# Will this change to a Trainium2 kernel pass its check?

The kernel runs 3 model parts in a row (unet, rnnt, qwen05) on the 8 cores of one Trainium2 chip. It is written with Tile and Bass and kept as a source tree under src/, which a build step joins into one file. The check builds it, runs it in the instruction-level simulator with the race detector on, and compares the outputs with a reference. The source before the change passes.

## The change

~~~diff
--- a/src/common/attend.py
+++ b/src/common/attend.py
@@ -18,7 +18,26 @@
     def fillers(bank, count):
         for _ in range(count):
             nc.tensor.matmul(bank, lhsT=k.c.ident[:], rhs=fill[0][:, 0:512], start=True, stop=True)
+    def shape(n):
+        it, ps, rows = items[n], scores[n % len(scores)], items[n].q.shape[1]
+        return it, ps, rows, it.shape, soft[0:rows, n, :], ps[0:rows, 0 : it.shape[0], 0 : it.shape[1]]
+    def score(n):
+        it, ps, rows, (_, width), _, _ = shape(n)
+        for x, (b, first, keys) in enumerate(it.keys):
+            more = it.masked and x == len(it.keys) - 1
+            mm = nc.tensor.matmul(ps[0:rows, b, first : first + keys.shape[1]], lhsT=it.q, rhs=keys, start=True, stop=not more)
+        if it.masked:
+            mm = nc.tensor.matmul(ps[:, 0, width - 128 : width], lhsT=k.c.ident[:], rhs=mask, start=False, stop=True)
+        scored[n] = s.pe.up(mm)
+    ahead = min(total, len(scores))
+    score(0)
     for step in range(total + lag + 1):
+        n = step
+        if n < total:
+            _, _, _, _, w, view = shape(n)
+            s.dve.wait(s.pe, scored[n])
+            peaks[n] = s.dve.up(nc.vector.tensor_reduce(out=w[:, 0:1], in_=view, axis=AX.XY, op=ALU.max, negate=True))
+        beside(s, step, False)
         n = step - lag
         if 0 <= n < total:
             it, bank, rows = items[n], banks(turns[n % 2]), items[n].q.shape[1]
@@ -36,26 +55,19 @@
             copied[n] = line, line.up(copy(pt[n % 2][:, 0 : tiles * rows], turn.view(bank, 128, tiles * rows)))
             if fill:
                 fillers(scores[n % len(scores)][:, 0, :], fill[1])
+            if n + ahead < total:
+                score(n + ahead)
         n = step
         if n < total:
-            it, ps, rows = items[n], scores[n % len(scores)], items[n].q.shape[1]
-            (count, width), w = it.shape, soft[0:rows, n, :]
-            view = ps[0:rows, 0:count, 0:width]
-            for x, (b, first, keys) in enumerate(it.keys):
-                more = it.masked and x == len(it.keys) - 1
-                mm = nc.tensor.matmul(ps[0:rows, b, first : first + keys.shape[1]], lhsT=it.q, rhs=keys, start=True, stop=not more)
-            if it.masked:
-                mm = nc.tensor.matmul(ps[:, 0, width - 128 : width], lhsT=k.c.ident[:], rhs=mask, start=False, stop=True)
-            scored[n] = s.pe.up(mm)
-            s.dve.wait(s.pe, scored[n])
-            peaks[n] = s.dve.up(nc.vector.tensor_reduce(out=w[:, 0:1], in_=view, axis=AX.XY, op=ALU.max, negate=True))
-            beside(s, step, False)
+            _, _, rows, (count, width), w, view = shape(n)
             s.act.wait(s.dve, peaks[n])
             if n >= len(p):
                 s.act.wait(s.pe, turned[n - len(p)])
             out = p[n % len(p)][0:rows, 0 : width * count].rearrange("p (b c) -> p b c", c=width)
             exps[n] = s.act.up(nc.scalar.activation(out=out, in_=view, func=ACTF.Exp, bias=w[:, 0:1], scale=1.0, accum_out=w[:, 1:2]))
         beside(s, step, True)
+        if step + 1 < ahead:
+            score(step + 1)
         n = step - lag - 1
         if n >= 0:
             it, rows = items[n], items[n].q.shape[1]
--- a/src/common/stream.py
+++ b/src/common/stream.py
@@ -1,7 +1,7 @@
 from typing import NamedTuple
 from src.common.arena import BYTES
 RING = 4
-PIECE = 340_000
+PIECE = 250_000
 class Load(NamedTuple):
     tensor: object
     out: object
--- a/src/qwen05/config.py
+++ b/src/qwen05/config.py
@@ -9,9 +9,9 @@
 HID = 608
 HT = ((0, 128), (128, 128), (256, 128), (384, 128), (512, 96))
 EPS = 1e-6
-FILL = 10
-STEP_FILL = (1, 3)
-WARM = (3, 6, 2, 0)
+FILL = 6
+STEP_FILL = (1, 2)
+WARM = (0, 6, 2, 0)
 ROW, MIX, PART, LANES = 0, 1, 2, 4
 OUT = 8
 FIRST = 640
--- a/src/qwen05/heads.py
+++ b/src/qwen05/heads.py
@@ -33,7 +33,7 @@
                 norm.step(s, steps[step, late])
         scores = [k.arena.pairs[x][:, b : b + 1, :] for x in (0, 3) for b in range(2)]
         fill = (self.w.v[:].rearrange("p t c -> p (t c)"), *cf.STEP_FILL)
-        done = attend.run(k, s, self.items(), p.p, p.pt, h.soft, p.mask[:], scores, (4, 5), (2, 0), 0, 4, lambda n: n > 1, fill, beside)
+        done = attend.run(k, s, self.items(), p.p, p.pt, h.soft, p.mask[:], scores, (4, 5), (2, 0), 0, 3, lambda n: n > 1, fill, beside)
         for t in range(2):
             s.finished(s.dve, done[3 - 2 * t], h.mix[t])
     def send(self):
--- a/src/qwen05/tables.py
+++ b/src/qwen05/tables.py
@@ -26,14 +26,14 @@
         for i in (0, 2):
             s.dve.up(v.tensor_scalar_mul(p.cols[:, i : i + 1], p.cols[:, i : i + 1], 0.125))
 def angles(k, p):
-    nc, v, psum = k.nc, k.nc.vector, k.arena.over(5, 6)
+    nc, v, psum = k.nc, k.nc.vector, k.arena.over(6)
     dve = [*p.angles, *p.angles4, p.cos, p.sin, *psum]
     with order.section(k, pe=[k.c.ident, *p.angles4, *psum], dve=dve) as s:
         for n, (src, wide, out, signs) in enumerate(((p.angles[0], p.angles4[0], p.cos, (1, 1)), (p.angles[1], p.angles4[1], p.sin, (-1, 1)))):
             for b in range(4):
                 count = s.dve.up(v.tensor_scalar_mul(wide[:, :, b, :], src[:], float(signs[b % 2])))
             s.pe.wait(s.dve, count)
-            ps = k.arena.banks(5 + n).bitcast(BF16)
+            ps = k.arena.banks(6 + n).bitcast(BF16)
             for i in range(4):
                 mm = nc.tensor.transpose(ps[:, i * 128 : i * 128 + 128], wide[:, i, :, :].rearrange("p b c -> p (b c)"), k.c.ident[:])
             s.dve.wait(s.pe, s.pe.up(mm))
--- a/src/schedule.py
+++ b/src/schedule.py
@@ -19,27 +19,25 @@
     send, beside = k.stream.send, k.stream.beside
     def in_unet(stage):
         if stage == "conv1":
-            send(unet_load.second(k, u) + [by_sp] + rnnt_load.w_in(k, r, 0, 1))
+            send(unet_load.second(k, u) + [by_sp] + rnnt_load.w_in(k, r, 1, 2))
             beside(values + rnnt_load.first(k, r))
             qwen_tables.fixed(k, q)
         elif stage == "norm3":
             rnnt_layer.prepare(k, r)
         elif stage == "conv2":
-            send(rnnt_load.w_in(k, r, 1, 3))
+            send(rnnt_load.w_in(k, r, 2, 5))
             beside(qwen_load.vectors(k, q))
         elif stage == "heads":
-            send(rnnt_load.second(k, r)[:1] + unet_load.fourth(k, u) + rnnt_load.w_in(k, r, 3, 5))
+            send(unet_load.fourth(k, u) + rnnt_load.second(k, r)[:1])
         elif stage == "residual":
-            k.stream.early = 2
             send(rnnt_load.second(k, r)[1:] + rnnt_load.third(k, r))
-            k.stream.early = 0
     def ahead():
         calls = rnnt_layer.ahead(k, r)
+        qwen_tables.angles(k, q)
         gates.append(k.stream.opened)
         return calls, [r.w_back, r.state0, *k.arena.over(4)]
     def in_qwen(i, stage):
         if stage == "start":
-            qwen_tables.angles(k, q)
             fill.run(k, k.arena.pairs[2], r.w_in, qwen_config.FILL)
         elif i == 0 and stage == "project b":
             send(qwen_load.up(k, w[0], 0))
@@ -55,7 +53,7 @@
         elif i == 1 and stage == "up a":
             send(qwen_load.down(k, w[1], 1))
     with tc.manual_schedule(), k.x.open(u.shared + q.shared):
-        send(unet_load.first(k, u))
+        send(unet_load.first(k, u) + rnnt_load.w_in(k, r, 0, 1))
         beside(unet_load.rows(k, u)[1])
         by_sp, alike, values = unet_load.third(k, u)
         beside(alike)
--- a/src/unet/config.py
+++ b/src/unet/config.py
@@ -6,8 +6,8 @@
 HEAD = 64
 LAST = 512
 MINE = 96
-STEP_FILL = (1, 2)
-FILL = (6, 5, 3)
+STEP_FILL = (1, 1)
+FILL = (2, 3, 2)
 RESID, MIX, ROWS = 10, 5, 3
 SPLIT = (4, 6)
 GAINS = ("g_r1", "b_r1", "b_c1c", "time", "g_r2", "b_r2", "b_c2c", "g_at", "b_at", "b_o")
--- a/src/unet/heads.py
+++ b/src/unet/heads.py
@@ -15,15 +15,8 @@
     parts["act"] += [p.soft, *p.p, *p.pt]
     parts["dve"] += [p.soft, *p.pt, p.last]
     with order.section(k, **parts) as s:
-        q, keys = project.emit(k, s, p)
-        ready = s.act.n, s.dve.n
-        def beside(s, step, late):
-            if late and step == 0:
-                s.pe.wait(s.act, ready[0])
-                s.pe.wait(s.dve, ready[1])
-        s.pe.wait(s.act, q)
-        s.pe.wait(s.dve, keys)
-        counts = attend.run(k, s, items(p), p.p, p.pt, p.soft, None, [k.arena.pairs[n] for n in (0, 3, 2)], (2, 3), (2, 3), 448, 3, fill=(p.every[0][0], *cf.STEP_FILL), beside=beside)
+        beside = project.emit(k, s, p)
+        counts = attend.run(k, s, items(p), p.p, p.pt, p.soft, None, [k.arena.pairs[n] for n in (0, 3, 2)], (2, 3), (2, 3), 448, 2, fill=(p.every[0][0], *cf.STEP_FILL), beside=beside)
         for t in range(6):
             s.finished(s.dve, counts[t], p.mix[t])
     k.x.scatter([(cf.MIX, p.mixes[16 * t : 16 * t + 16, :, :], p.mix[t][:]) for t in range(6)], "R (S s) d -> S s R d")
--- a/src/unet/project.py
+++ b/src/unet/project.py
@@ -12,41 +12,63 @@
 def uses(k, p):
     banks, every = k.arena.over(), p.every[0]
     return dict(
-        pe=[p.qrows, k.c.ident, p.wqk, p.wk2, p.wq2, p.wv, p.mine, *every, *banks], act=[*banks, p.q, p.q2, p.k2, p.bq8, p.qcols],
+        pe=[p.qrows, k.c.ident, p.wqk, p.wk2, p.wq2, p.wv, p.mine, *every, *banks], act=[*banks, p.q, p.q2, p.k2, p.v, p.bq8, p.qcols],
         dve=[*banks, p.k, p.v, p.qcols, p.bq8, p.bv], pool=[p.mine, *every])
 def emit(k, s, p):
-    nc, v, pairs, every = k.nc, k.nc.vector, k.arena.pairs, p.every[0]
+    nc, v, pairs, every, tiles = k.nc, k.nc.vector, k.arena.pairs, p.every[0], range(cf.KT)
     turned = columns.to_columns(k, s, p.qcols[:], [p.qrows[:]], 2)
     s.dve.wait(s.dve, turned)
     v.tensor_scalar_mul(p.bq8[0:64, 0:1], p.qcols[0:64, 0:1], 0.125)
     s.act.wait(s.dve, s.dve.up(v.tensor_scalar_mul(p.bq8[:, 1:2], p.qcols[:, 2:3], 0.125)))
     own_positions(k, s, p, every)
-    for t in range(cf.KT):
-        for w, pair in ((p.wqk, pairs[0]), (p.wk2, pairs[3])):
-            for b in range(2):
-                mm = nc.tensor.matmul(pair[:, b, 0 : cf.HALF], lhsT=w[:, t, :], rhs=every[t][:, b * cf.HALF : (b + 1) * cf.HALF], start=t == 0, stop=t == cf.KT - 1)
-                if pair is pairs[0] and t == b == 0:
-                    k.stream.open(mm)
-            if t == cf.KT - 1:
-                s.pe.up(mm)
-    own, both = s.pe.n - 1, s.pe.n
+    def product(pair, w, t):
+        for b in range(2):
+            mm = nc.tensor.matmul(pair[:, b, 0 : cf.HALF], lhsT=w[:, t, :], rhs=every[t][:, b * cf.HALF : (b + 1) * cf.HALF], start=t == 0, stop=t == cf.KT - 1)
+            if pair is pairs[0] and t == b == 0:
+                k.stream.open(mm)
+        return mm
+    def value(b, t):
+        for r in range(2):
+            at = (2 * b + r) * 128
+            out = k.arena.banks(3 + b)[:, r * 192 : r * 192 + 192]
+            mm = nc.tensor.matmul(out, lhsT=every[t][:, at : at + 128], rhs=p.wv[:, t, :], start=t == r == 0, stop=t == cf.KT - 1, skip_group_check=True)
+        return mm
+    for t in tiles:
+        own = product(pairs[0], p.wqk, t)
+        if t == cf.KT - 1:
+            own = s.pe.up(own)
+        both = product(pairs[3], p.wk2, t)
+        if t < 2:
+            for b in range(3):
+                value(b, t)
+    both = s.pe.up(both)
+    for t in (2, 3):
+        for b in range(3):
+            value(b, t)
     s.act.wait(s.pe, own)
-    q = s.act.up(nc.scalar.activation(out=p.q[:].rearrange(TWO, b=2), in_=pairs[0][0:64, :, 0 : cf.HALF], func=ACTF.Identity, scale=0.125, bias=p.bq8[0:64, 0:1]))
     s.dve.wait(s.pe, own)
-    keys = s.dve.up(v.tensor_scalar(out=p.k[:].rearrange(TWO, b=2), in0=pairs[0][64:128, :, 0 : cf.HALF], scalar1=p.qcols[64:128, 0:1], scalar2=None, op0=ALU.add))
+    s.pe.wait(s.act, s.act.up(nc.scalar.activation(out=p.q[:].rearrange(TWO, b=2), in_=pairs[0][0:64, :, 0 : cf.HALF], func=ACTF.Identity, scale=0.125, bias=p.bq8[0:64, 0:1])))
+    s.pe.wait(s.dve, s.dve.up(v.tensor_scalar(out=p.k[:].rearrange(TWO, b=2), in0=pairs[0][64:128, :, 0 : cf.HALF], scalar1=p.qcols[64:128, 0:1], scalar2=None, op0=ALU.add)))
     s.act.wait(s.pe, both)
     s.act.up(nc.scalar.activation(out=p.k2[:].rearrange(TWO, b=2), in_=pairs[3][:, :, 0 : cf.HALF], func=ACTF.Identity, scale=1.0, bias=p.qcols[:, 1:2]))
-    for b in range(3):
-        ps = k.arena.banks(3 + b)
-        for r in range(2):
-            at = (2 * b + r) * 128
-            mm = matmul.accumulate(k, ps[:, r * 192 : r * 192 + 192], ((every[t][:, at : at + 128], p.wv[:, t, :]) for t in range(cf.KT)))
-        s.dve.wait(s.pe, s.pe.up(mm))
-        s.dve.up(v.tensor_copy(p.v[:, 2 * b : 2 * b + 2, :], ps[:, 0 : cf.HALF].rearrange("p (r c) -> p r c", r=2)))
-    ps = k.arena.banks(2)[:, 0 : cf.MINE]
-    s.pe.wait(s.pool, s.pool.n)
-    s.pe.wait(s.dve, turned)
-    s.act.wait(s.pe, s.pe.up(matmul.accumulate(k, ps, ((p.wq2[:, t, :], p.mine[:, t, :]) for t in range(cf.KT)))))
-    s.act.up(nc.scalar.activation(out=p.q2[:], in_=ps, func=ACTF.Identity, scale=0.125, bias=p.bq8[:, 1:2]))
-    return q, keys
+    alone = s.act.n
+    copied = []
+    def copy(line, copy, b):
+        copied.append((line, line.up(copy(p.v[:, 2 * b : 2 * b + 2, :], k.arena.banks(3 + b)[:, 0 : cf.HALF].rearrange("p (r c) -> p r c", r=2)))))
+    def beside(s, step, late):
+        if step == 0 and not late:
+            for b in (2, 0, 1):
+                line = s.dve if b == 1 else s.act
+                line.wait(s.pe, s.pe.up(value(b, cf.KT - 1)))
+                copy(line, v.tensor_copy if b == 1 else nc.scalar.copy, b)
+            ps = k.arena.banks(2)[:, 0 : cf.MINE]
+            s.pe.wait(s.pool, s.pool.n)
+            s.pe.wait(s.dve, turned)
+            s.act.wait(s.pe, s.pe.up(matmul.accumulate(k, ps, ((p.wq2[:, t, :], p.mine[:, t, :]) for t in tiles))))
+            s.act.up(nc.scalar.activation(out=p.q2[:], in_=ps, func=ACTF.Identity, scale=0.125, bias=p.bq8[:, 1:2]))
+            s.pe.wait(s.act, alone)
+        elif step == 1 and late:
+            for line, n in copied:
+                s.pe.wait(line, n)
+    return beside
 
~~~

## Review

The diff moves scoring ahead in attend.run, splits the value projection in project.emit and moves qwen_tables.angles. This first look reads src/common/attend.py, the first hunk's file, from its top. Which waits ordered the score banks, soft, p and pt before the change, and what does each step of the loop wait on?

~~~text
$ cat -n src/common/attend.py | sed -n '1,80p'
1	from typing import NamedTuple
2	from concourse import mybir
3	from src.common import matmul
4	from src.common import turn
5	ALU, ACTF, AX = mybir.AluOpType, mybir.ActivationFunctionType, mybir.AxisListType
6	class Item(NamedTuple):
7	    q: object
8	    keys: list
9	    shape: tuple
10	    masked: bool
11	    values: list
12	    bias: object
13	    out: object
14	def run(k, s, items, p, pt, soft, mask, scores, turns, outs, at, lag, by_act=lambda n: n % 3 != 1, fill=None, beside=lambda s, step, late: None):
15	    nc, banks = k.nc, k.arena.banks
16	    total = len(items)
17	    scored, peaks, exps, turned, copied, inverse, mixed, done = ([None] * total for _ in range(8))
18	    def fillers(bank, count):
19	        for _ in range(count):
20	            nc.tensor.matmul(bank, lhsT=k.c.ident[:], rhs=fill[0][:, 0:512], start=True, stop=True)
21	    for step in range(total + lag + 1):
22	        n = step - lag
23	        if 0 <= n < total:
24	            it, bank, rows = items[n], banks(turns[n % 2]), items[n].q.shape[1]
25	            tiles, w = len(it.values), soft[0:rows, n, :]
26	            if n == 0 and fill:
27	                fillers(banks(turns[1]), fill[2])
28	            if n >= 2 and turns == outs:
29	                s.pe.wait(s.dve, done[n - 2])
30	            s.pe.wait(s.act, exps[n])
31	            turned[n] = s.pe.up(turn.blocks(k, bank, [p[n % len(p)][0:rows, r * 128 : r * 128 + 128] for r in range(tiles)], rows))
32	            s.dve.wait(s.act, exps[n])
33	            inverse[n] = s.dve.up(nc.vector.reciprocal(w[:, 2:3], w[:, 1:2]))
34	            line, copy = (s.act, nc.scalar.copy) if by_act(n) else (s.dve, nc.vector.tensor_copy)
35	            line.wait(s.pe, turned[n])
36	            copied[n] = line, line.up(copy(pt[n % 2][:, 0 : tiles * rows], turn.view(bank, 128, tiles * rows)))
37	            if fill:
38	                fillers(scores[n % len(scores)][:, 0, :], fill[1])
39	        n = step
40	        if n < total:
41	            it, ps, rows = items[n], scores[n % len(scores)], items[n].q.shape[1]
42	            (count, width), w = it.shape, soft[0:rows, n, :]
43	            view = ps[0:rows, 0:count, 0:width]
44	            for x, (b, first, keys) in enumerate(it.keys):
45	                more = it.masked and x == len(it.keys) - 1
46	                mm = nc.tensor.matmul(ps[0:rows, b, first : first + keys.shape[1]], lhsT=it.q, rhs=keys, start=True, stop=not more)
47	            if it.masked:
48	                mm = nc.tensor.matmul(ps[:, 0, width - 128 : width], lhsT=k.c.ident[:], rhs=mask, start=False, stop=True)
49	            scored[n] = s.pe.up(mm)
50	            s.dve.wait(s.pe, scored[n])
51	            peaks[n] = s.dve.up(nc.vector.tensor_reduce(out=w[:, 0:1], in_=view, axis=AX.XY, op=ALU.max, negate=True))
52	            beside(s, step, False)
53	            s.act.wait(s.dve, peaks[n])
54	            if n >= len(p):
55	                s.act.wait(s.pe, turned[n - len(p)])
56	            out = p[n % len(p)][0:rows, 0 : width * count].rearrange("p (b c) -> p b c", c=width)
57	            exps[n] = s.act.up(nc.scalar.activation(out=out, in_=view, func=ACTF.Exp, bias=w[:, 0:1], scale=1.0, accum_out=w[:, 1:2]))
58	        beside(s, step, True)
59	        n = step - lag - 1
60	        if n >= 0:
61	            it, rows = items[n], items[n].q.shape[1]
62	            ps, w = banks(outs[n % 2])[0:rows, at : at + 64], soft[0:rows, n, :]
63	            if n >= 2 and turns != outs:
64	                s.pe.wait(s.dve, done[n - 2])
65	            s.pe.wait(*copied[n])
66	            mixed[n] = s.pe.up(matmul.accumulate(k, ps, ((pt[n % 2][:, r * rows : r * rows + rows], v) for r, v in enumerate(it.values))))
67	            s.dve.wait(s.pe, mixed[n])
68	            s.dve.wait(s.dve, inverse[n])
69	            done[n] = s.dve.up(nc.vector.scalar_tensor_tensor(out=it.out, in0=ps, scalar=w[:, 2:3], in1=it.bias, op0=ALU.mult, op1=ALU.add))
70	    return done
~~~

attend.py showed scores reuse guarded by s.pe.wait on exps[n] at line 30 before the fillers at 38 and the scores at 44, with lag a parameter of run. The diff moves the waits of the projection into project.emit. Which order and waits does src/unet/project.py give pairs 0 and 3, banks 2 to 5, p.v and p.q2 before the change?

~~~text
$ cat -n src/unet/project.py | sed -n '1,60p'
1	from concourse import bass, mybir
2	from src.common import columns
3	from src.common import matmul
4	from src.unet import config as cf
5	ALU, ACTF = mybir.AluOpType, mybir.ActivationFunctionType
6	TWO = "p (b c) -> p b c"
7	def own_positions(k, s, p, every):
8	    pid = k.nc.gpsimd.partition_id()
9	    for t in range(cf.KT):
10	        src = every[t][:].rearrange("p (n r s) -> p n r s", r=8, s=16)[:, :, bass.ds(pid, 1), :]
11	        s.pool.up(k.nc.gpsimd.tensor_copy(p.mine[:, t, :].rearrange("p (n r s) -> p n r s", r=1, s=16), src))
12	def uses(k, p):
13	    banks, every = k.arena.over(), p.every[0]
14	    return dict(
15	        pe=[p.qrows, k.c.ident, p.wqk, p.wk2, p.wq2, p.wv, p.mine, *every, *banks], act=[*banks, p.q, p.q2, p.k2, p.bq8, p.qcols],
16	        dve=[*banks, p.k, p.v, p.qcols, p.bq8, p.bv], pool=[p.mine, *every])
17	def emit(k, s, p):
18	    nc, v, pairs, every = k.nc, k.nc.vector, k.arena.pairs, p.every[0]
19	    turned = columns.to_columns(k, s, p.qcols[:], [p.qrows[:]], 2)
20	    s.dve.wait(s.dve, turned)
21	    v.tensor_scalar_mul(p.bq8[0:64, 0:1], p.qcols[0:64, 0:1], 0.125)
22	    s.act.wait(s.dve, s.dve.up(v.tensor_scalar_mul(p.bq8[:, 1:2], p.qcols[:, 2:3], 0.125)))
23	    own_positions(k, s, p, every)
24	    for t in range(cf.KT):
25	        for w, pair in ((p.wqk, pairs[0]), (p.wk2, pairs[3])):
26	            for b in range(2):
27	                mm = nc.tensor.matmul(pair[:, b, 0 : cf.HALF], lhsT=w[:, t, :], rhs=every[t][:, b * cf.HALF : (b + 1) * cf.HALF], start=t == 0, stop=t == cf.KT - 1)
28	                if pair is pairs[0] and t == b == 0:
29	                    k.stream.open(mm)
30	            if t == cf.KT - 1:
31	                s.pe.up(mm)
32	    own, both = s.pe.n - 1, s.pe.n
33	    s.act.wait(s.pe, own)
34	    q = s.act.up(nc.scalar.activation(out=p.q[:].rearrange(TWO, b=2), in_=pairs[0][0:64, :, 0 : cf.HALF], func=ACTF.Identity, scale=0.125, bias=p.bq8[0:64, 0:1]))
35	    s.dve.wait(s.pe, own)
36	    keys = s.dve.up(v.tensor_scalar(out=p.k[:].rearrange(TWO, b=2), in0=pairs[0][64:128, :, 0 : cf.HALF], scalar1=p.qcols[64:128, 0:1], scalar2=None, op0=ALU.add))
37	    s.act.wait(s.pe, both)
38	    s.act.up(nc.scalar.activation(out=p.k2[:].rearrange(TWO, b=2), in_=pairs[3][:, :, 0 : cf.HALF], func=ACTF.Identity, scale=1.0, bias=p.qcols[:, 1:2]))
39	    for b in range(3):
40	        ps = k.arena.banks(3 + b)
41	        for r in range(2):
42	            at = (2 * b + r) * 128
43	            mm = matmul.accumulate(k, ps[:, r * 192 : r * 192 + 192], ((every[t][:, at : at + 128], p.wv[:, t, :]) for t in range(cf.KT)))
44	        s.dve.wait(s.pe, s.pe.up(mm))
45	        s.dve.up(v.tensor_copy(p.v[:, 2 * b : 2 * b + 2, :], ps[:, 0 : cf.HALF].rearrange("p (r c) -> p r c", r=2)))
46	    ps = k.arena.banks(2)[:, 0 : cf.MINE]
47	    s.pe.wait(s.pool, s.pool.n)
48	    s.pe.wait(s.dve, turned)
49	    s.act.wait(s.pe, s.pe.up(matmul.accumulate(k, ps, ((p.wq2[:, t, :], p.mine[:, t, :]) for t in range(cf.KT)))))
50	    s.act.up(nc.scalar.activation(out=p.q2[:], in_=ps, func=ACTF.Identity, scale=0.125, bias=p.bq8[:, 1:2]))
51	    return q, keys
~~~

project.py lines 34-50 showed p.q2 written last on ACT from bank 2, after p.k2, with the values copied at 45; the new copies on ACT would precede p.q2. One open hazard is a score that reads p.q2 or p.k2 too early. From src/unet/heads.py of the diff: which items use p.q2, p.k2 and p.v, and what section covers them?

~~~text
$ cat -n src/unet/heads.py | sed -n '1,50p'
1	from src.common import attend
2	from src.common import order
3	from src.unet import config as cf
4	from src.unet import project
5	def item(p, q, keys, first, out):
6	    halves = [(b, 0, keys[:, b * cf.HALF : (b + 1) * cf.HALF]) for b in range(2)]
7	    return attend.Item(q=q, keys=halves, shape=(2, cf.HALF), masked=False, values=[p.v[:, r, first : first + cf.HEAD] for r in range(6)], bias=p.bv[0 : q.shape[1], first : first + cf.HEAD], out=out)
8	def items(p):
9	    own = [item(p, p.q[:, t * 128 : t * 128 + 128], p.k, 0, p.mix[t][:]) for t in range(6)]
10	    rows = [slice(j * cf.HEAD, (j + 1) * cf.HEAD) for j in range(2)]
11	    return own + [item(p, p.q2[x, :], p.k2[x, :], cf.HEAD * (j + 1), p.last[:, x]) for j, x in enumerate(rows)]
12	def run(k, p):
13	    parts = project.uses(k, p)
14	    parts["pe"] += [p.q, p.k, p.q2, p.k2, p.v, *p.p, *p.pt]
15	    parts["act"] += [p.soft, *p.p, *p.pt]
16	    parts["dve"] += [p.soft, *p.pt, p.last]
17	    with order.section(k, **parts) as s:
18	        q, keys = project.emit(k, s, p)
19	        ready = s.act.n, s.dve.n
20	        def beside(s, step, late):
21	            if late and step == 0:
22	                s.pe.wait(s.act, ready[0])
23	                s.pe.wait(s.dve, ready[1])
24	        s.pe.wait(s.act, q)
25	        s.pe.wait(s.dve, keys)
26	        counts = attend.run(k, s, items(p), p.p, p.pt, p.soft, None, [k.arena.pairs[n] for n in (0, 3, 2)], (2, 3), (2, 3), 448, 3, fill=(p.every[0][0], *cf.STEP_FILL), beside=beside)
27	        for t in range(6):
28	            s.finished(s.dve, counts[t], p.mix[t])
29	    k.x.scatter([(cf.MIX, p.mixes[16 * t : 16 * t + 16, :, :], p.mix[t][:]) for t in range(6)], "R (S s) d -> S s R d")
~~~

heads.py lines 9-11 showed items 0 to 5 reading p.q and p.k, items 6 and 7 reading p.q2 and p.k2; score 6 would follow the wait on exps[3]. Open next: attend's other callers and who places w_in. Where do attend.run callers, w_in, angles, stream.early and to_columns appear in src?

~~~text
$ grep -rnE 'attend\.run|w_in\b|angles|\.early|def to_columns|\bPIECE\b|stream\.opened|\bp\.cos\b' src
src/qwen05/tables.py:28:def angles(k, p):
src/qwen05/tables.py:30:    dve = [*p.angles, *p.angles4, p.cos, p.sin, *psum]
src/qwen05/tables.py:31:    with order.section(k, pe=[k.c.ident, *p.angles4, *psum], dve=dve) as s:
src/qwen05/tables.py:32:        for n, (src, wide, out, signs) in enumerate(((p.angles[0], p.angles4[0], p.cos, (1, 1)), (p.angles[1], p.angles4[1], p.sin, (-1, 1)))):
src/qwen05/project.py:16:        rope = [*h.raw, *h.t1, *h.t2, h.q, h.k, p.cos, p.sin]
src/qwen05/project.py:42:            s.dve.up(v.tensor_mul(h.t1[j][:], h.raw[j][:], p.cos[:, at]))
src/qwen05/plan.py:44:        put = k.arena.region("angles")
src/qwen05/plan.py:45:        self.angles = [put(f"q_angle{i}", [128, 4, 32], BF16) for i in range(2)]
src/qwen05/plan.py:46:        self.angles4 = [put(f"q_angle4{i}", [128, 4, 4, 32], BF16) for i in range(2)]
src/qwen05/load.py:34:    return loads + [whole(t, ins[n][:, :].rearrange("(i p) c -> p i c", p=128)) for t, n in zip(p.angles, ("cos", "sin"))]
src/qwen05/heads.py:36:        done = attend.run(k, s, self.items(), p.p, p.pt, h.soft, p.mask[:], scores, (4, 5), (2, 0), 0, 4, lambda n: n > 1, fill, beside)
src/schedule.py:22:            send(unet_load.second(k, u) + [by_sp] + rnnt_load.w_in(k, r, 0, 1))
src/schedule.py:28:            send(rnnt_load.w_in(k, r, 1, 3))
src/schedule.py:31:            send(rnnt_load.second(k, r)[:1] + unet_load.fourth(k, u) + rnnt_load.w_in(k, r, 3, 5))
src/schedule.py:33:            k.stream.early = 2
src/schedule.py:35:            k.stream.early = 0
src/schedule.py:38:        gates.append(k.stream.opened)
src/schedule.py:42:            qwen_tables.angles(k, q)
src/schedule.py:43:            fill.run(k, k.arena.pairs[2], r.w_in, qwen_config.FILL)
src/common/arena.py:30:    "angles": (205, 207.5),
src/common/stream.py:4:PIECE = 340_000
src/common/stream.py:17:    n, count = load.out.shape[1], -(-size(load) // PIECE)
src/common/stream.py:25:        self.early = 0
src/common/stream.py:32:        gates, parts = [*gates] + [self.opened + self.early] * (len(groups) - len(gates)), []
src/common/stream.py:34:            if sum(size(load) for load in group) <= PIECE:
src/common/stream.py:57:            if self.opened + self.early:
src/common/stream.py:58:                self.other.wait_ge(self.gate, self.opened + self.early)
src/common/order.py:19:        self.early = []
src/common/order.py:21:        self.early.append((line, n, tensors))
src/common/order.py:33:    lines.early = []
src/common/order.py:41:        for line, n, tensors in [(getattr(lines, e), getattr(lines, e).n, t) for e, t in uses.items()] + lines.early:
src/common/columns.py:2:def to_columns(k, s, cols, parts, bank):
src/rnnt/lstm.py:33:            yield lambda i=i, m=m, t=t: add(k, gates(k, g)[:, i, :], p.w_in[:, t, m * 128 : m * 128 + 128], x[:, t, 0 : cf.ROWS])
src/rnnt/lstm.py:38:    with order.section(k, pe=[p.w_in, x, p.w_back, p.trail, *psum], act=[*work, *psum], dve=dve) as s:
src/rnnt/layer.py:18:    for uses in (project.uses(k, p), up.uses(k, p), down.uses(k, p), dict(pe=[p.w_in])):
src/rnnt/layer.py:23:        fill.emit(k, k.arena.banks(6), p.w_in, cf.FILL)
src/rnnt/plan.py:7:        self.w_in, self.w_back = put("r_win", [128, 5, 2560], BF16), put("r_wback", [128, 5, 2560], BF16)
src/rnnt/load.py:6:def w_in(k, p, lo, hi):
src/rnnt/load.py:7:    return [matrix(p.w_in, k.group("rnnt_")["w_in"])[lo:hi]]
src/unet/layer.py:10:        k.stream.early = 1
(42 lines in all)
~~~

The grep listed attend.run once, in src/qwen05/heads.py line 36, besides src/unet/heads.py line 26 read before, put p.angles at region "angles" of arena.py line 30, and r_win in src/rnnt/plan.py line 7. The diff lowers PIECE to 250_000 and drops early = 2. How does src/common/stream.py split loads, gate them and count semaphores?

~~~text
$ cat -n src/common/stream.py | sed -n '1,75p'
1	from typing import NamedTuple
2	from src.common.arena import BYTES
3	RING = 4
4	PIECE = 340_000
5	class Load(NamedTuple):
6	    tensor: object
7	    out: object
8	    source: object
9	def whole(tensor, source):
10	    return Load(tensor, tensor[:], source)
11	def size(load):
12	    n = BYTES[load.tensor.dtype]
13	    for x in load.out.shape:
14	        n *= x
15	    return n
16	def pieces(load):
17	    n, count = load.out.shape[1], -(-size(load) // PIECE)
18	    step = -(-n // count)
19	    return [Load(load.tensor, load.out[:, x : min(x + step, n)], load.source[:, x : min(x + step, n)]) for x in range(0, n, step)]
20	class Stream:
21	    def __init__(self, k):
22	        self.tc, self.queue = k.tc, k.nc.sync
23	        self.ring = [k.tc.alloc_semaphore(f"load{i}") for i in range(RING)]
24	        self.gate, self.opened, self.turn = k.tc.alloc_semaphore("gate"), 0, 0
25	        self.early = 0
26	        self.other, self.batches = k.nc.scalar, 0
27	    def open(self, inst):
28	        inst.then_inc(self.gate, 1)
29	        self.opened += 1
30	        return self.opened
31	    def send(self, groups, gates=()):
32	        gates, parts = [*gates] + [self.opened + self.early] * (len(groups) - len(gates)), []
33	        for gate, group in zip(gates, groups):
34	            if sum(size(load) for load in group) <= PIECE:
35	                parts.append((gate, group))
36	            else:
37	                parts += [(gate, [piece]) for load in group for piece in pieces(load)]
38	        done, counts, passed = {}, {}, 0
39	        with self.tc.tile_critical(done=done):
40	            for gate, group in parts:
41	                if gate > passed:
42	                    self.queue.wait_ge(self.gate, gate)
43	                    passed = gate
44	                sem = self.ring[self.turn % RING]
45	                self.turn += 1
46	                if counts.get(sem):
47	                    self.queue.wait_ge(sem, counts[sem])
48	                for load in group:
49	                    self.queue.dma_start(out=load.out, in_=load.source).then_inc(sem, 16)
50	                counts[sem] = counts.get(sem, 0) + 16 * len(group)
51	                done[(sem, counts[sem])] = [t[:] for t in {load.tensor.name: load.tensor for load in group}.values()]
52	    def beside(self, loads):
53	        tensors = {load.tensor.name: load.tensor for load in loads}.values()
54	        landed = self.tc.alloc_semaphore(f"load_act{self.batches}")
55	        self.batches += 1
56	        with self.tc.tile_critical(done={(landed, 16 * len(loads)): [t[:] for t in tensors]}):
57	            if self.opened + self.early:
58	                self.other.wait_ge(self.gate, self.opened + self.early)
59	            for load in loads:
60	                self.other.dma_start(out=load.out, in_=load.source).then_inc(landed, 16)
~~~

The same grep has the first w_in piece at src/schedule.py line 22 and the angles call at line 42; the diff moves them to the opening send and into ahead. Which layers, gates and sends stand around these lines, and in what order do they run before the angles and heads code?

~~~text
$ cat -n src/schedule.py | sed -n '1,80p'
1	from src.common import fill
2	from src.common.kernel import Kernel
3	from src.qwen05 import config as qwen_config
4	from src.qwen05 import layer as qwen_layer
5	from src.qwen05 import load as qwen_load
6	from src.qwen05 import norm as qwen_norm
7	from src.qwen05 import plan as qwen_plan
8	from src.qwen05 import tables as qwen_tables
9	from src.rnnt import layer as rnnt_layer
10	from src.rnnt import load as rnnt_load
11	from src.rnnt import plan as rnnt_plan
12	from src.unet import layer as unet_layer
13	from src.unet import load as unet_load
14	from src.unet import plan as unet_plan
15	def run(tc, ins, outs):
16	    k = Kernel(tc, ins, outs)
17	    u, r, q = unet_plan.Plan(k), rnnt_plan.Plan(k), qwen_plan.Plan(k)
18	    w = [qwen_plan.Weights(k, i) for i in range(2)]
19	    send, beside = k.stream.send, k.stream.beside
20	    def in_unet(stage):
21	        if stage == "conv1":
22	            send(unet_load.second(k, u) + [by_sp] + rnnt_load.w_in(k, r, 0, 1))
23	            beside(values + rnnt_load.first(k, r))
24	            qwen_tables.fixed(k, q)
25	        elif stage == "norm3":
26	            rnnt_layer.prepare(k, r)
27	        elif stage == "conv2":
28	            send(rnnt_load.w_in(k, r, 1, 3))
29	            beside(qwen_load.vectors(k, q))
30	        elif stage == "heads":
31	            send(rnnt_load.second(k, r)[:1] + unet_load.fourth(k, u) + rnnt_load.w_in(k, r, 3, 5))
32	        elif stage == "residual":
33	            k.stream.early = 2
34	            send(rnnt_load.second(k, r)[1:] + rnnt_load.third(k, r))
35	            k.stream.early = 0
36	    def ahead():
37	        calls = rnnt_layer.ahead(k, r)
38	        gates.append(k.stream.opened)
39	        return calls, [r.w_back, r.state0, *k.arena.over(4)]
40	    def in_qwen(i, stage):
41	        if stage == "start":
42	            qwen_tables.angles(k, q)
43	            fill.run(k, k.arena.pairs[2], r.w_in, qwen_config.FILL)
44	        elif i == 0 and stage == "project b":
45	            send(qwen_load.up(k, w[0], 0))
46	        elif i == 0 and stage == "up a":
47	            send(qwen_load.down(k, w[0], 0) + qwen_load.projections(k, w[1], 1))
48	        elif i == 0 and stage == "up b":
49	            send(qwen_load.gate(k, w[1], 1))
50	        elif i == 1 and stage == "project a":
51	            send(qwen_load.mixed(k, w[1], 1, 0) + qwen_load.mixed(k, w[1], 1, 1))
52	        elif i == 1 and stage == "project b":
53	            send(qwen_load.up(k, w[1], 1))
54	            k.rows(1, enumerate(q.out1))
55	        elif i == 1 and stage == "up a":
56	            send(qwen_load.down(k, w[1], 1))
57	    with tc.manual_schedule(), k.x.open(u.shared + q.shared):
58	        send(unet_load.first(k, u))
59	        beside(unet_load.rows(k, u)[1])
60	        by_sp, alike, values = unet_load.third(k, u)
61	        beside(alike)
62	        k.table("Silu")
63	        gates = []
64	        unet_layer.run(k, u, in_unet, ahead)
65	        send(qwen_load.mixed(k, w[0], 0, 0) + qwen_load.mixed(k, w[0], 0, 1), gates * 2)
66	        k.table("Sigmoid")
67	        gates = rnnt_layer.steps(k, r, u.y, u.yrows, u.yout)
68	        unet_layer.send(k, u)
69	        send(qwen_load.gate(k, w[0], 0, 0, 3) + rnnt_load.fourth(k, r) + qwen_load.projections(k, w[0], 0) + qwen_load.gate(k, w[0], 0, 3), gates)
70	        k.table("Exp")
71	        qwen_tables.vectors(k, q)
72	        rnnt_layer.mlp(k, r, u.yrows)
73	        k.x.arrive(hold=True)
74	        k.store(0, u.slots, range(6))
75	        qwen_norm.first(k, q, r.yrows, r)
76	        qwen_layer.run(k, q, w, in_qwen)
77	        k.behind_sends()
78	        for h in q.halves:
79	            k.rows(2, zip(h.tiles, h.slots), k.nc.scalar if h.g else None)
~~~

stream.py lines 32 and 41-43 showed that gates hold a send until opened plus early where no gate is given; 47 orders ring reuse; schedule.py lines 22-35 and 58-64 showed the sends and hooks. Whether early = 2 guarded memory is open. From schedule.py line 64, where does src/unet/layer.py call each stage and ahead, and what do its sections hold?

~~~text
$ cat -n src/unet/layer.py | sed -n '1,70p'
1	from src.unet import enter
2	from src.unet import heads
3	from src.unet import leave
4	from src.unet import norms
5	def run(k, p, during, ahead):
6	    pairs = k.arena.pairs
7	    enter.run(k, p)
8	    norms.first(k, p)
9	    def beside(stage):
10	        k.stream.early = 1
11	        during(stage)
12	        k.stream.early = 0
13	    beside("conv1")
14	    norms.second(k, p, pairs[0])
15	    beside("conv2")
16	    norms.third(k, p, pairs[3], lambda: during("norm3"))
17	    k.table("Exp")
18	    heads.run(k, p)
19	    during("heads")
20	    leave.residual(k, p)
21	    during("residual")
22	    leave.run(k, p, *ahead())
23	def send(k, p):
24	    leave.send(k, p)
~~~

Line 30 of the arena, from the earlier grep, places angles at 205 to 207.5. The diff has w_in and angles written earlier and the scores of pairs 0, 3 and 2 beside banks 2 to 5. Which regions and banks does src/common/arena.py define, and which of them overlap?

~~~text
$ cat -n src/common/arena.py | sed -n '1,80p'
1	from concourse import mybir
2	F32, BF16 = mybir.dt.float32, mybir.dt.bfloat16
3	BYTES = {F32: 4, BF16: 2}
4	BANK = 512
5	KB = 1024
6	SIZE = 207 * KB + 512
7	REGIONS = {
8	    "consts": (0, 1.75),
9	    "tables": (1.75, 11.25),
10	    "unet out": (11.25, 12.5),
11	    "unet weights": (12.5, 27.5),
12	    "rnnt rows": (12.5, 15.25),
13	    "qwen first": (15.25, 22.5),
14	    "rnnt weights": (27.5, 109),
15	    "unet gathers": (54, 62),
16	    "unet convs": (62, 68.5),
17	    "qwen weights 1": (27.5, 70.5),
18	    "qwen half 0": (70.75, 97.75),
19	    "qwen shared": (97.75, 109),
20	    "qwen half 1": (109, 141.5),
21	    "unet work": (109, 145.5),
22	    "rnnt work": (109, 141.5),
23	    "rnnt vectors": (145.5, 151.5),
24	    "rnnt state": (165.5, 166.25),
25	    "rnnt out": (22.5, 27.5),
26	    "unet slots": (151.75, 161.75),
27	    "qwen weights 0": (162, 205),
28	    "zeros": (162, 164),
29	    "unet more": (164, 165.5),
30	    "angles": (205, 207.5),
31	    "qwen slots": (162, 190),
32	}
33	class Arena:
34	    def __init__(self, tc):
35	        self.nc = tc.nc
36	        self.slab = self.nc.alloc_sbuf_tensor("arena", [128, SIZE], mybir.dt.uint8)
37	        self.base = self.nc.sbuf_base - SIZE
38	        sizes = {0: 2, 2: 1, 3: 1, 4: 2, 6: 2}
39	        self.psum = {n: self.nc.alloc_psum_tensor(f"banks{n}", [128, count, BANK], F32) for n, count in sizes.items()}
40	        self.pairs = {n // 2: self.psum[n] for n in (0, 4, 6)}
41	    def banks(self, n):
42	        return self.psum[n][:, 0, :] if n in self.psum else self.psum[n - 1][:, 1, :]
43	    def over(self, *banks):
44	        return [t for n, t in self.psum.items() if not banks or {n, n + t.shape[1] - 1} & set(banks)]
45	    def region(self, name):
46	        return Region(self, *(int(kb * KB) for kb in REGIONS[name]))
47	class Region:
48	    def __init__(self, arena, at, end):
49	        self.arena, self.at, self.end = arena, at, end
50	    def __call__(self, name, shape, dtype):
51	        size = BYTES[dtype]
52	        for n in shape[1:]:
53	            size *= n
54	        at, self.at = self.at, self.at + -(-size // 32) * 32
55	        assert at % 32 == 0 and self.at <= self.end, (name, self.at / KB, self.end / KB)
56	        return self.arena.nc.alloc_sbuf_tensor_at(name, list(shape), dtype, offset=self.arena.base + at)
~~~

arena.py line 30 gave angles 205 to 207.5 KB, apart from other regions; rnnt weights 27.5 to 109 overlaps unet gathers and convs, and layer.py line 21 sends after residual. Open: value() starts a bank once for two products, emit calls it for tiles 2 and 3 in a loop of their own, and the first entry of WARM becomes 0. Where are skip_group_check, KT, WARM, fillers and the rnnt tiles set?

~~~text
$ grep -rnE 'skip_group_check|\bKT\b.*=|cf\.WARM|cf\.FILL|put\(f?"r_|region\("(rnnt|unet)|^def (second|third|w_in|emit|run)\(k, (p|bank)|p\.angles\b.*load' src
src/qwen05/norm.py:36:            ps = turn.view(ps, 128, cf.KT * cf.ROWS).rearrange("p (k s) -> p k s", s=cf.ROWS)
src/qwen05/norm.py:57:                s.pe.up(nc.tensor.matmul(out, lhsT=mine, rhs=rows[:, part], start=at == 0, stop=True, skip_group_check=True))
src/qwen05/config.py:3:KT = 7
src/qwen05/layer.py:13:def run(k, p, weights, during):
src/qwen05/layer.py:24:            warm(w, cf.WARM[0])
src/qwen05/layer.py:28:            warm(w, cf.WARM[1])
src/qwen05/layer.py:33:        warm(w, cf.WARM[2])
src/qwen05/layer.py:37:        warm(w, cf.WARM[3])
src/qwen05/project.py:24:        def product(out, wt, tiles=range(cf.KT), gate=False):
src/qwen05/plan.py:53:        out = k.arena.region("rnnt out")
src/qwen05/mixed.py:18:                mm = k.nc.tensor.matmul(h.x[b], lhsT=h.mixt[:, r, :], rhs=w, start=False, stop=True, skip_group_check=True)
src/qwen05/fold.py:15:                mm = k.nc.tensor.matmul(h.x[b], lhsT=self.p.fold[:, i, :], rhs=h.parts[i][:, cols[b]], start=False, stop=True, skip_group_check=True)
src/qwen05/load.py:33:        loads.append(Load(p.rows, p.rows[at : at + cf.KT, :], ins[name][i].rearrange("(t p) -> t p", p=128)))
src/common/fill.py:3:def emit(k, bank, w, count):
src/common/fill.py:10:def run(k, pair, w, count):
src/rnnt/config.py:3:KT = 5
src/rnnt/lstm.py:11:    return k.nc.tensor.matmul(out, lhsT=lhs, rhs=rhs, start=False, stop=True, skip_group_check=True)
src/rnnt/lstm.py:24:            mm = k.nc.tensor.matmul(out[:, lo : lo + n, :], lhsT=k.c.ident[:], rhs=rhs, start=True, stop=True, skip_group_check=True)
src/rnnt/lstm.py:34:def run(k, p, x, xrows, copy):
src/rnnt/layer.py:23:        fill.emit(k, k.arena.banks(6), p.w_in, cf.FILL)
src/rnnt/project.py:10:    return k.nc.tensor.matmul(out, lhsT=lhs, rhs=rhs, start=start, stop=True, skip_group_check=True)
src/rnnt/plan.py:6:        put = k.arena.region("rnnt weights")
src/rnnt/plan.py:7:        self.w_in, self.w_back = put("r_win", [128, 5, 2560], BF16), put("r_wback", [128, 5, 2560], BF16)
src/rnnt/plan.py:8:        self.w_o = put("r_wo", [128, 5, 640], BF16)
src/rnnt/plan.py:9:        self.w_up, self.w_down = put("r_wup", [128, 5, 1280], BF16), put("r_wdown", [128, 10, 640], BF16)
src/rnnt/plan.py:10:        put = k.arena.region("rnnt vectors")
src/rnnt/plan.py:11:        self.rows, self.cols = put("r_rows", [COUNT, 128], BF16), put("r_cols", [128, COUNT], F32)
src/rnnt/plan.py:12:        self.bias = put("r_bias", [64, 2, 640], BF16)
src/rnnt/plan.py:13:        self.hc = [put("r_h0", [16, 640], BF16), put("r_c0", [16, 640], BF16)]
src/rnnt/plan.py:14:        put = k.arena.region("rnnt rows")
src/rnnt/plan.py:15:        self.yrows = put("r_yrows", [64, 640], BF16)
src/rnnt/plan.py:16:        put = k.arena.region("rnnt work")
src/rnnt/plan.py:17:        state = k.arena.region("rnnt state")
src/rnnt/plan.py:19:        group = lambda name, n=1: [put(f"r_{name}{g}", [128, n * len(tiles), 16], F32) for g, tiles in enumerate(GROUPS)]
src/rnnt/plan.py:21:        self.trail = put("r_trail", [128, 5, 64], BF16)
src/rnnt/plan.py:22:        self.stats, self.mv, self.w = put("r_stats", [64, 2, 6], F32), put("r_mv", [64, 2], F32), put("r_w", [64, 8], F32)
src/rnnt/plan.py:23:        self.hn, self.h = put("r_hn", [64, 640], BF16), put("r_h", [128, 5, 64], BF16)
src/rnnt/plan.py:24:        self.sq, self.scaled = put("r_sq", [64, 640], BF16), put("r_scaled", [64, 640], BF16)
src/rnnt/plan.py:25:        self.hid = put("r_hid", [128, 10, 64], BF16)
src/rnnt/load.py:6:def w_in(k, p, lo, hi):
(60 lines in all)
~~~

From the diff's hunk in src/common/attend.py: the early beside call still follows the peak, but now comes before the lagged block of its step. The qwen lag goes from 4 to 3 with four score banks. What does that callback do on each engine, and which waits does the first score rely on?

~~~text
$ cat -n src/qwen05/heads.py | sed -n '1,60p'
1	from src.common import attend
2	from src.common import order
3	from src.qwen05 import config as cf
4	class Heads(order.Stage):
5	    def __init__(self, k, p, h, w, norm=None, behind=False):
6	        self.k, self.p, self.h, self.w, self.norm, self.behind = k, p, h, w, norm, behind
7	    def items(self):
8	        p, h, out = self.p, self.h, []
9	        for n in range(4):
10	            j, t = n % 2, h.tiles[1 - n // 2]
11	            rows, own = slice(j * cf.HEAD, (j + 1) * cf.HEAD), 128 * (t % 2 + 1)
12	            keys = [(0, cf.HALF * f.g, f.k[rows, :]) for f in p.halves[: h.g]] + [(0, cf.HALF * h.g, h.k[rows, 0:own])]
13	            values = [p.halves[r // 2].v[:, r % 2, rows] for r in range(t + 1)]
14	            q = h.q[rows, t % 2 * 128 : t % 2 * 128 + 128]
15	            out.append(attend.Item(q=q, keys=keys, shape=(1, 128 * (t + 1)), masked=True, values=values, bias=p.bv[:, self.w.layer, rows], out=h.mix[t % 2][:, rows]))
16	        return out
17	    def uses(self):
18	        k, p, h = self.k, self.p, self.h
19	        psum, known = k.arena.over(0, 2, 4, 6), [x for f in p.halves[: h.g + 1] for x in (f.k, f.v)]
20	        parts = dict(pe=[h.q, self.w.v, *known, p.mask, k.c.ident, *p.p, *p.pt, *psum], act=[*psum, h.soft, *p.p, *p.pt], dve=[*psum, h.soft, *p.pt, p.bv])
21	        for line, tensors in (self.norm.uses() if self.norm else {}).items():
22	            parts[line] = parts.get(line, []) + tensors
23	        return parts
24	    def emit(self, s):
25	        k, p, h, norm = self.k, self.p, self.h, self.norm
26	        for line, n in h.ready if self.behind else ():
27	            s.pe.wait(line, n)
28	        steps = {(0, False): 1, (1, True): 2} if norm else {}
29	        if norm:
30	            norm.step(s, 0)
31	        def beside(s, step, late):
32	            if (step, late) in steps:
33	                norm.step(s, steps[step, late])
34	        scores = [k.arena.pairs[x][:, b : b + 1, :] for x in (0, 3) for b in range(2)]
35	        fill = (self.w.v[:].rearrange("p t c -> p (t c)"), *cf.STEP_FILL)
36	        done = attend.run(k, s, self.items(), p.p, p.pt, h.soft, p.mask[:], scores, (4, 5), (2, 0), 0, 4, lambda n: n > 1, fill, beside)
37	        for t in range(2):
38	            s.finished(s.dve, done[3 - 2 * t], h.mix[t])
39	    def send(self):
40	        k, h = self.k, self.h
41	        if self.norm:
42	            self.norm.send()
43	        k.x.scatter([(h.lane + cf.MIX, h.mixes[16 * t : 16 * t + 16, :, :], h.mix[t][:]) for t in (1, 0)], "R (S s) d -> S s R d")
~~~

stream.py uses tile_critical with done counts, and sections come from src/common/order.py, found by grep. Moved loads and p.v on ACT depend on how a section takes and releases tiles. How does order.section enter, wait, count and finish, and what do wait, up and finished do?

~~~text
$ cat -n src/common/order.py | sed -n '1,60p'
1	from contextlib import contextmanager
2	class Line:
3	    def __init__(self, tc, engine, name):
4	        self.engine, self.sem, self.n = engine, tc.alloc_semaphore(name), 0
5	    def up(self, inst):
6	        inst.then_inc(self.sem, 1)
7	        self.n += 1
8	        return self.n
9	    def wait(self, other, n):
10	        if n > 0:
11	            self.engine.wait_ge(other.sem, n)
12	    def own(self):
13	        self.wait(self, self.n)
14	class Lines:
15	    def __init__(self, tc):
16	        nc = tc.nc
17	        self.pe, self.act, self.dve = Line(tc, nc.tensor, "pe"), Line(tc, nc.scalar, "act"), Line(tc, nc.vector, "dve")
18	        self.pool = Line(tc, nc.gpsimd, "pool")
19	        self.early = []
20	    def finished(self, line, n, *tensors):
21	        self.early.append((line, n, tensors))
22	def look(k, name, tensors):
23	    nc, t = k.nc, k.c.looks[name]
24	    for out in [t, *tensors]:
25	        at = out[0:1, out.shape[1] - 1 : out.shape[1]] if out is not t else t[0:1, 0:1]
26	        if name == "act":
27	            nc.scalar.copy(at, t[0:1, 4:5])
28	        else:
29	            (nc.vector if name == "dve" else nc.gpsimd).memset(at, 0.0)
30	@contextmanager
31	def section(k, early={}, **uses):
32	    done, lines = {}, k.lines
33	    lines.early = []
34	    for name in uses:
35	        getattr(lines, name).n = 0
36	    with k.tc.tile_critical(done=done):
37	        for name in sorted(set(uses) - {"pe"}) if "pe" in uses else ():
38	            uses[name] = [*uses[name], k.c.looks[name]]
39	            look(k, name, early.get(name, ()))
40	        yield lines
41	        for line, n, tensors in [(getattr(lines, e), getattr(lines, e).n, t) for e, t in uses.items()] + lines.early:
42	            done.setdefault((line.sem, n), []).extend(t[:] for t in tensors)
43	def joined(k, *stages):
44	    uses = {}
45	    for stage in stages:
46	        for line, tensors in stage.uses().items():
47	            uses[line] = uses.get(line, []) + tensors
48	    with section(k, **uses) as s:
49	        for stage in stages:
50	            stage.emit(s)
51	    for stage in stages:
52	        stage.send()
53	class Stage:
54	    def __init__(self, k):
55	        self.k = k
56	    def uses(self):
57	        return {}
58	    def send(self):
59	        pass
60	class Table(Stage):
~~~

order.py lines 31-42 showed a section as a tile_critical with counts zeroed at entry; heads.py lines 24-36 showed norm steps around scores; the order of issue stays score 0, norm 1, score 1, norm 2. Still open: angles now runs between leave.residual and leave.run (layer.py 20-22). Do banks 6 and 7 carry live sums across that point in leave?

~~~text
$ cat -n src/unet/leave.py | sed -n '1,70p'
1	from src.common import matmul
2	from src.common import order
3	from src.common import turn
4	from src.unet import config as cf
5	def residual(k, p):
6	    k.nc.sync.dma_start(out=p.resid[:], in_=p.resid_d[:, :].rearrange("(k p) t -> p k t", p=128))
7	def run(k, p, gaps, touched):
8	    nc, banks, psum = k.nc, k.arena.banks, k.arena.over(0, 2)
9	    pe, n = [p.mixes, p.last, p.mixt, p.wo, p.y, k.c.ident, *psum, *touched], cf.MINE
10	    third = -(-len(gaps) // 3)
11	    def fill(i):
12	        for mm in gaps[third * i : third * i + third]:
13	            mm()
14	    with order.section(k, pe=pe, dve=[p.mixt, p.resid, p.y, p.yrows, *psum]) as s:
15	        pairs_of_heads = [p.mixes[:, 2 * r : 2 * r + 2, :].rearrange("t r d -> t (r d)") for r in range(4)]
16	        s.dve.wait(s.pe, s.pe.up(turn.blocks(k, banks(0), [*pairs_of_heads, p.last[:]], n)))
17	        fill(0)
18	        s.pe.wait(s.dve, s.dve.up(nc.vector.tensor_copy(p.mixt[:].rearrange("p r t -> p (r t)"), turn.view(banks(0), 128, 5 * n))))
19	        for m in range(5):
20	            mm = matmul.accumulate(k, banks(2)[:, m * n : m * n + n], ((p.wo[:, r, m * 128 : m * 128 + 128], p.mixt[:, r, :]) for r in range(5)), gate=m == 0)
21	        s.dve.wait(s.pe, s.pe.up(mm))
22	        fill(1)
23	        flat = "p m t -> p (m t)"
24	        done = s.dve.up(nc.vector.tensor_add(p.y[:].rearrange(flat), banks(2)[:, 0 : 5 * n], p.resid[:].rearrange(flat)))
25	        s.finished(s.dve, done, p.y)
26	        s.pe.wait(s.dve, done)
27	        fill(2)
28	        s.dve.wait(s.pe, s.pe.up(turn.blocks(k, banks(1), [p.y[:, m, :] for m in range(5)], 128)))
29	        s.dve.up(nc.vector.tensor_copy(p.yrows[:], turn.view(banks(1), n, cf.C)))
30	def send(k, p):
31	    k.x.gather([(cf.ROWS, p.slots[:], p.yout[:])], "R t c -> S t R c", hold=None)
~~~

leave.py lines 8-29 showed banks 0, 1 and 2 named there and banks 6 and 7 not, with only the caller's touched list added; schedule.py line 39 gives over(4) for that. This closes the moved transposes against leave.run itself. Still open are the bank-wide start flag and the region of p.cos and p.sin. Does the changed kernel pass the check?

## Verdict

1. Scores now run ahead; the value products of the last tile, the value copies and p.q2 move into beside at step 0. Before, attend.py 30 and heads.py 18-25 guarded banks.
2. Scores 1 and 2: PE waits for alone (p.k2, pair 3) in step 0, and for the three copies before score 2 takes banks 4 and 5. Closed.
3. p.q2: heads.py 9-11 use it from item 6; score 6 follows the wait on exps[3], a later ACT count than p.q2. Turn 0 overwrites bank 2 after exps[0]. Closed.
4. Score n+3 follows the wait on exps[n]; each wait names an already issued count, so no cycle inside the section.
5. Qwen: four items, four banks, lag 3; PE order is unchanged around norm steps (qwen05/heads.py 28-34), and bank 0 is reused for output after exps[0]. Closed.
6. w_in lies at 27.5 to 52.5 KB (rnnt/plan.py 6-7), below gathers at 54. Dropping early loosens a gate; whether it guarded other tiles was not read, likely not.
7. Angles use banks 6 and 7; leave.py 8-29 names 0, 1, 2. The region of p.cos and p.sin was not read: open, likely "tables".
8. Heaviest: value() starts each bank once for two products. Whether start covers the whole bank was not read; norm.py 57 has a like form, which closes nothing. Open, likely sound. WARM 0 was already used at index 3; likely harmless.

Forecast: passes.

## The check

~~~text
tile_stack_unet_rnnt_qwen05.py: 47 modules, 1653 lines
Relative error of output 0 in the simulator: 2.669e-03
Relative error of output 1 in the simulator: 3.640e-03
Relative error of output 2 in the simulator: 4.242e-03
1 passed
~~~

## What the pass rests on

The check passed with relative errors 2.669e-03, 3.640e-03 and 4.242e-03, so no open hazard showed in this run; a pass does not tell which wait carried it. The diff shows beside waiting at step 1 for the three value copies before score 2 takes banks 4 and 5. Does the kernel still pass without those waits?

In src/unet/project.py beside makes PE wait at step 1 for the copies of banks 3, 4 and 5 into p.v. Score 2 writes pair 2, which is banks 4 and 5, right afterwards. The wait for alone is issued on an ACT count taken before these copies, so it does not cover them. Without the loop, nothing orders score 2 after the DVE copy of bank 4 and the ACT copy of bank 5, and the race detector should stop the run on a PSUM overwrite.

~~~diff
--- a/src/unet/project.py
+++ b/src/unet/project.py
@@ -67,8 +67,5 @@
             s.act.wait(s.pe, s.pe.up(matmul.accumulate(k, ps, ((p.wq2[:, t, :], p.mine[:, t, :]) for t in tiles))))
             s.act.up(nc.scalar.activation(out=p.q2[:], in_=ps, func=ACTF.Identity, scale=0.125, bias=p.bq8[:, 1:2]))
             s.pe.wait(s.act, alone)
-        elif step == 1 and late:
-            for line, n in copied:
-                s.pe.wait(line, n)
     return beside
 
~~~

Data race: RaceCondition in the simulator between the PE matmuls of score 2 on banks 4 and 5 and the DVE or ACT copies that read those banks into p.v.

~~~text
tile_stack_unet_rnnt_qwen05.py: 47 modules, 1650 lines
E   concourse.bass_interp.WorkerRaceCondition: Worker process crashed during simulation: 1 (exit code 1), 2 (exit code 1), 3 (exit code 1), 4 (exit code 1), 5 (exit code 1), 6 (exit code 1), 7 (exit code 1), 8 (exit code 1)
E   Worker 1 raised bass_rust.PsumBankConflict: PSUM bank conflict (core 0): PE WRITE(banks4) and the earlier Activation READ(banks4) both use PSUM bank 5, partitions 0-31, and nothing orders them: the earlier instruction is Activation instruction #51 and engine PE is only synchronized with Activation instructions through #50. Two engines may not access one 2048-byte PSUM bank within the same 32-partition quadrant at the same time, reads included and whether or not their bytes overlap (here partitions 0-127 on Activation and 0-127 on PE): the bank is one single-ported RAM per partition and the hardware does not arbitrate. On trn2 the NEFF runs to completion and NRT reports TRAINIUM_NC_ERROR_TYPE_PSUM_COLLISION (NRT_EXEC_COMPLETED_WITH_ERR, code 1004), a colliding read can return corrupted data and a colliding Activation or DVE write is mostly dropped; measured for every pairing of a PE write, an Activation read or write and a DVE read or write in one block, clean across quadrants and across banks. Order the two with a semaphore wait, or put them on different banks. (neuron-cc's sched
E   Prior Instruction I-823 : ACT TensorCopy wait:S[pe]>=18 out=[dt.bfloat16@timed_kernel/u_v_160_set+768:[[1152, 128], [1, 384]]] in=[dt.float32@banks4_set+512:[[1024, 128], [1, 384]]]  update:S[act]++1 layer=timed_kernel
E   Current Instruction I-851 :  PE Matmult out=[dt.float32@banks4_set+512:[[1024, 128], [1, 384]]] in=[dt.bfloat16@timed_kernel/u_k_157_set+384:[[768, 64], [1, 384]], dt.bfloat16@timed_kernel/u_q_156_set+256:[[768, 64], [1, 128]]] start_tensor_calc=True stop_tensor_calc=True tile_size=(64, 128) tile_position=(0, 0)  update:S[pe]++1 layer=timed_kernel
E   Prior READ AP: PhysicalAccessPattern(ap=[[1024, 128], [1, 384]], offset=512, dtype=dt.float32, dynamic_ap_info=None, memref='banks4', memsetref='banks4_set', shape_register=None, bass_ap=None)
E   Current WRITE AP: PhysicalAccessPattern(ap=[[1024, 128], [1, 384]], offset=512, dtype=dt.float32, dynamic_ap_info=None, memref='banks4', memsetref='banks4_set', shape_register=None, bass_ap=None)
E   Prior Instruction Traceback:
E     File "test_sim_stack_unet_rnnt_qwen05.py", line 1161, in test_tile_stack_unet_rnnt_qwen05
E       _rtest()
E     File "test_sim_stack_unet_rnnt_qwen05.py", line 867, in test_tile_stack_unet_rnnt_qwen05
E       _ret = tile_stack_unet_rnnt_qwen05_kernel(tc, ins, outs)
E     File "src/main.py:6, in tile_stack_unet_rnnt_qwen05_kernel
E       schedule__run(tc, ins, outs)
E     File "src/schedule.py:62, in schedule__run
E       unet_layer__run(k, u, in_unet, ahead)
E     File "src/unet/layer.py:18, in unet_layer__run
E       unet_heads__run(k, p)
E     File "src/unet/heads.py:19, in unet_heads__run
E       counts = common_attend__run(k, s, unet_heads__items(p), p.p, p.pt, p.soft, None, [k.arena.pairs[n] for n in (0, 3, 2)], (2, 3), (2, 3), 448, 2, fill=(p.every[0][0], *unet_config__STEP_FILL), beside=beside)
E     File "src/common/attend.py:40, in common_attend__run
E       beside(s, step, False)
E     File "src/unet/project.py:63, in beside
E       copy(line, v.tensor_copy if b == 1 else nc.scalar.copy, b)
E     File "src/unet/project.py:57, in copy
E       copied.append((line, line.up(copy(p.v[:, 2 * b : 2 * b + 2, :], k.arena.banks(3 + b)[:, 0 : unet_config__HALF].rearrange("p (r c) -> p r c", r=2)))))
E   Current Instruction Traceback:
E     File "test_sim_stack_unet_rnnt_qwen05.py", line 1161, in test_tile_stack_unet_rnnt_qwen05
E       _rtest()
E     File "test_sim_stack_unet_rnnt_qwen05.py", line 867, in test_tile_stack_unet_rnnt_qwen05
E       _ret = tile_stack_unet_rnnt_qwen05_kernel(tc, ins, outs)
E     File "src/main.py:6, in tile_stack_unet_rnnt_qwen05_kernel
E       schedule__run(tc, ins, outs)
E     File "src/schedule.py:62, in schedule__run
E       unet_layer__run(k, u, in_unet, ahead)
E     File "src/unet/layer.py:18, in unet_layer__run
E       unet_heads__run(k, p)
E     File "src/unet/heads.py:19, in unet_heads__run
E       counts = common_attend__run(k, s, unet_heads__items(p), p.p, p.pt, p.soft, None, [k.arena.pairs[n] for n in (0, 3, 2)], (2, 3), (2, 3), 448, 2, fill=(p.every[0][0], *unet_config__STEP_FILL), beside=beside)
E     File "src/common/attend.py:70, in common_attend__run
E       score(step + 1)
E     File "src/common/attend.py:28, in score
E       mm = nc.tensor.matmul(ps[0:rows, b, first : first + keys.shape[1]], lhsT=it.q, rhs=keys, start=True, stop=not more)
E   (The other workers' errors are in this exception's `raised`, and on stderr.)
1 failed
~~~

## Why

The changed kernel passes. In src/unet/project.py, beside makes PE wait at late step 1 for the counts in copied. These cover the copies of banks 3, 4 and 5 into p.v, before score 2 in src/common/attend.py writes banks 4 and 5. With that loop removed, the run ended in WorkerRaceCondition with PsumBankConflict on bank 5: PE was synchronized with Activation through instruction #50, while the copy was #51. The message shows the ACT copy of bank 5; the runs do not isolate the DVE copy of bank 4, the ACT copy of bank 3, the start flag in value() or the moved loads and angles.

In these runs, score 2 held where PE first waited for the value copies out of its banks, and failed where that wait was gone.

Read before the verdict: src/common/attend.py:1-80, src/unet/project.py:1-60, src/unet/heads.py:1-50, src/common/stream.py:1-75, src/schedule.py:1-80, src/unet/layer.py:1-70, src/common/arena.py:1-80, src/qwen05/heads.py:1-60, src/common/order.py:1-60, src/unet/leave.py:1-70.
